# Will this change to a Trainium2 kernel pass its check?

The kernel runs 3 model parts in a row (wavlm, owsm, tinymoe) on the 8 cores of one Trainium2 chip. It is written with Tile and Bass and kept as a source tree under src/, which a build step joins into one file. The check builds it, runs it in the instruction-level simulator with the race detector on, and compares the outputs with a reference. The source before the change passes.

## The change

~~~diff
--- a/src/common/conv.py
+++ b/src/common/conv.py
@@ -1,10 +1,12 @@
-from src.common.hw import ALU
+from src.common.hw import ACT, ALU
 from src.common.mm import mm
 def diagonals(cx, out, columns):
     for j, col in enumerate(columns):
-        cx.nc.vector.tensor_scalar(out[:, j, :], cx.consts.ident[:], col, None, ALU.mult)
         if j % 3 == 2:
+            cx.nc.scalar.activation(out[:, j, :], cx.consts.ident[:], ACT.Copy, scale=col)
             yield
+        else:
+            cx.nc.vector.tensor_scalar(out[:, j, :], cx.consts.ident[:], col, None, ALU.mult)
 def convolve(cx, ps, diag, shifted, start=True):
     taps = diag.shape[1]
     for j in range(taps):
--- a/src/common/norm.py
+++ b/src/common/norm.py
@@ -15,7 +15,7 @@
         self.plan, self.name = plan, name
     def get(self, part):
         return self.plan.fresh(self.name + part)
-def layer_norm(cx, tiles, z, order, count, out, bank, gain=None, bias=None):
+def layer_norm(cx, tiles, z, order, count, out, bank, gain=None, bias=None, parts=None):
     nc = cx.nc
     m, n = z.shape[1], z.shape[2]
     c, sq, r = tiles.get("_c"), tiles.get("_sq"), tiles.get("_r")
@@ -28,7 +28,10 @@
     column_sums(cx, ps[:, 0:n], [sq[:, t, :] for t in order])
     yield
     inverse_root(cx, r[:], ps[:, 0:n], count, cx.consts.eps[:, 0:1])
-    nc.vector.tensor_tensor(out if gain is None else c[:], c[:], over(r[:], m), ALU.mult)
+    dst = out if gain is None else c[:]
+    for first, end, done in parts or [(0, m, lambda: None)]:
+        nc.vector.tensor_tensor(dst[:, first:end, :], c[:, first:end, :], over(r[:], end - first), ALU.mult)
+        done()
     if gain is not None:
         for t in range(m):
             g, b = gain[:, t : t + 1], bias[:, t : t + 1]
--- a/src/owsm/cgmlp.py
+++ b/src/owsm/cgmlp.py
@@ -3,15 +3,19 @@
 from src.common.mm import mm, over
 from src.common.norm import centre, column_sums, inverse_root
 from src.owsm.config import MLP, PAD, SEEN, TOK
-from src.owsm.handover import seen
+from src.owsm.handover import PART, seen
 MINE = MLP // CORES
 def inputs(cx, t, banks):
-    for n, i in enumerate((2, 3, 0, 1)):
-        ps = cx.arena.bank(banks[n % len(banks)], "o_in")[:, 0:TOK]
-        for k in range(SEEN):
-            mm(cx, ps, t.win[:, k, i * P : (i + 1) * P], seen(t, k), start=k == 0, stop=k == SEEN - 1)
+    order = (2, 3, 0, 1)
+    ps = {i: cx.arena.bank(bank, "o_in")[:, 0:TOK] for i, bank in zip(order, banks)}
+    for half in range(2):
+        for i in order:
+            for k in range(PART * half, PART * (half + 1)):
+                mm(cx, ps[i], t.win[:, k, i * P : (i + 1) * P], seen(t, k), start=k == 0, stop=k == SEEN - 1)
+        yield
+    for i in order:
         out = t.val[:, i % 2, :] if i > 1 else t.gate[:, i, 1 : TOK + 1]
-        cx.nc.scalar.activation(out, ps, ACT.Gelu_apprx_tanh, bias=t.bias[:, i : i + 1], scale=1.0)
+        cx.nc.scalar.activation(out, ps[i], ACT.Gelu_apprx_tanh, bias=t.bias[:, i : i + 1], scale=1.0)
 def local_stats(cx, t, bank):
     nc = cx.nc
     sums = cx.arena.bank(bank, "o_vsum")[:, 0:TOK]
--- a/src/owsm/handover.py
+++ b/src/owsm/handover.py
@@ -1,5 +1,6 @@
 from src.common.norm import layer_norm
 from src.owsm.config import D, REPEAT, SEEN
+PART = SEEN // 2
 class Narrow:
     def __init__(self, tiles):
         self.tiles = tiles
@@ -7,9 +8,12 @@
         tile = self.tiles.get(part)
         return tile if part == "_r" else tile[:, 0:SEEN, :]
 def take_over(cx, t, y0T, bank):
-    yield from layer_norm(cx, Narrow(t.norm_x), y0T, REPEAT, D, t.xmine[:], bank)
-    out = t.xh[:].rearrange("p r f n -> p r (f n)")
-    cx.exchange.gather("o_x", out, t.xmine[:].rearrange("p f n -> p (f n)"), "R p f -> S p R f")
+    def send(half):
+        at = slice(PART * half, PART * (half + 1))
+        out = t.xh[:, :, at, :].rearrange("p r f n -> p r (f n)")
+        cx.exchange.gather(f"o_x{half}", out, t.xmine[:, at, :].rearrange("p f n -> p (f n)"), "R p f -> S p R f")
+    parts = [(PART * h, PART * (h + 1), lambda h=h: send(h)) for h in range(2)]
+    yield from layer_norm(cx, Narrow(t.norm_x), y0T, REPEAT, D, t.xmine[:], bank, parts=parts)
 def seen(t, k):
     return t.xh[:, :, k, :]
 
--- a/src/owsm/merge.py
+++ b/src/owsm/merge.py
@@ -13,8 +13,10 @@
 def attention_branch(cx, t, bank):
     return branch(cx, t, bank, t.bo_rows, tiles_of(t, WO, KT // 2), [t.mixes[:, r] for r in range(KT)], 0)
 def gated_branch(cx, t, bank):
-    inputs = [t.gateds[:, r, f] for r in range(KT) for f in range(2)]
-    return branch(cx, t, bank, t.bout_rows, tiles_of(t, WOUT, KT // 2), inputs, HALF)
+    order = [(r, f) for f in range(2) for r in range(KT)]
+    weights = tiles_of(t, WOUT, KT // 2)
+    inputs = [t.gateds[:, r, f] for r, f in order]
+    return branch(cx, t, bank, t.bout_rows, [weights[2 * r + f] for r, f in order], inputs, HALF)
 def smooth(cx, t, branch_no, bank):
     first = branch_no * HALF
     ps = cx.arena.bank(bank, "o_smooth")[:, 0 : HALF * 2 * OWN].rearrange("p (m u n) -> p m u n", m=HALF, u=2)
--- a/src/owsm/mlp.py
+++ b/src/owsm/mlp.py
@@ -34,5 +34,6 @@
 def store(cx, t):
     rows = cx.outs[1][:, :]
     cx.nc.sync.dma_start(out=rows[0:OWN], in_=t.y1[:])
-    cx.nc.sync.dma_start(out=rows[OWN:].rearrange("(c n) d -> c n d", n=OWN), in_=t.y1_all, cond=cx.pid < 1)
+    out = rows[OWN:].rearrange("(c n) d -> n c d", n=OWN)
+    cx.nc.sync.dma_start(out=out, in_=t.y1_all.rearrange("c n d -> n c d"), cond=cx.pid < 1)
 
--- a/src/owsm/windows.py
+++ b/src/owsm/windows.py
@@ -13,10 +13,9 @@
     fill((v, v, v), t.sendm[:], t.parts[:, 0, :])
     out, src = (x[:].rearrange("p r u n -> p r (u n)") for x in (t.mixes, t.sendm))
     cx.exchange.scatter("o_mix", out, src, "R p S f -> S p R f")
-def send_gated(cx, t):
+def send_gated(cx, t, f):
     v, a = cx.nc.vector.tensor_copy, cx.nc.scalar.copy
-    for f in range(2):
-        fill((v, v, v) if f else (a, v, v), t.sendg[:, :, f], t.parts[:, 1 + f, :])
-    out, src = (x[:].rearrange("p r f u n -> p r (f u n)") for x in (t.gateds, t.sendg))
-    cx.exchange.scatter("o_gated", out, src, "R p S f -> S p R f")
+    fill((a, v, v), t.sendg[:, :, f], t.parts[:, 1 + f, :])
+    out, src = (x[:, :, f].rearrange("p r u n -> p r (u n)") for x in (t.gateds, t.sendg))
+    cx.exchange.scatter(f"o_gated{f}", out, src, "R p S f -> S p R f")
 
--- a/src/schedule.py
+++ b/src/schedule.py
@@ -33,7 +33,7 @@
 from src.wavlm.plan import make_plan as w_plan
 ORDERED = {getattr(mybir.EngineType, e) for e in ("PE", "Activation", "DVE", "SP")}
 TRANSFERS = ["w_mix", "w_ffn1_x", "w_ffn1_y", "w_ffn0_x", "w_ffn0_y", "w_y1", "w_y0"]
-TRANSFERS += ["o_x", "o_stats", "o_mix", "o_gated", "o_merge", "o_ffn_x", "o_ffn_y", "o_y1", "t_x", "t_parts"]
+TRANSFERS += ["o_x0", "o_x1", "o_stats", "o_mix", "o_gated0", "o_gated1", "o_merge", "o_ffn_x", "o_ffn_y", "o_y1", "t_x", "t_parts"]
 def run(tc, ins, outs):
     with tc.manual_schedule(engines=ORDERED):
         cx = Ctx(tc, ins, outs)
@@ -70,8 +70,10 @@
     w.pack.turn(7)
     w_qkv.two_heads(cx, w)
     w_qkv.third_head(cx, w)
+    attention = w_attend.attend(cx, w)
+    step(attention)
     w_qkv.values(cx, w)
-    finish(w_attend.attend(cx, w))
+    finish(attention)
     w_attend.send_mix(cx, w)
     w_load.turn_own(cx, w)
     warm(cx, 7, 14)
@@ -87,6 +89,7 @@
     f1 = w_ffn.make_ffn(cx, w, 1, ((0, 5), (6, 7)), (4, 3))
     f1.give_tokens()
     finish(f1.ups(0), zero)
+    prepared = o_prep.prepare(cx, o, 3)
     use(cx, "gelu")
     f1.activate(0)
     f0 = w_ffn.make_ffn(cx, w, 0, ((1, 2), (6, 7)), (2, 3))
@@ -96,7 +99,7 @@
     step(ups)
     cx.stream.after(cx.last_mm)
     o_load.load_qkv(cx, o)
-    finish(ups)
+    finish(ups, prepared)
     f1.activate(1)
     use(cx, "exp")
     finish(f1.downs(1))
@@ -108,7 +111,6 @@
     cx.stream.after(cx.last_mm)
     o_load.load_branches(cx, o)
     t_load.load_past(cx, t, "keys")
-    finish(o_prep.prepare(cx, o, 5))
     weave(last, ups)
     weave(o_hand.take_over(cx, o, w.y0T[:, :, W_OWN + PART :], 0), ups)
     finish(ups)
@@ -124,36 +126,39 @@
     finish(f0.downs(0))
     f0.park(w.parked)
     finish(o_prep.fold_qkv(cx, o, 5))
-    o_cgmlp.inputs(cx, o, (6, 7))
+    finish(o_cgmlp.inputs(cx, o, (6, 7, 0, 1)))
     cx.stream.after(cx.last_mm)
     o_load.load_merge(cx, o)
     o_load.load_ffn(cx, o)
     use(cx, "exp")
-    o_attend.queries_keys(cx, o, (0, 1))
-    weave(o_cgmlp.local_stats(cx, o, 4), o_attend.values(cx, o, (3, 5)))
+    o_attend.queries_keys(cx, o, (2, 3))
+    weave(o_cgmlp.local_stats(cx, o, 4), o_attend.values(cx, o, (5, 6)))
     attention, norm = o_attend.attend(cx, o, 5), o_cgmlp.norm_values(cx, o, (6, 7))
     finish(attention)
     o_win.send_mix(cx, o)
     finish(norm)
-    finish(o_cgmlp.gate(cx, o, (6, 7)))
-    o_win.send_gated(cx, o)
+    cx.stream.after(cx.last_mm)
+    t_load.load_past(cx, t, "vals")
+    gate = o_cgmlp.gate(cx, o, (6, 7))
+    for f in range(2):
+        step(gate)
+        o_win.send_gated(cx, o, f)
+    finish(o_merge.attention_branch(cx, o, 0))
+    o_merge.smooth(cx, o, 0, 1)
     keys = t_load.turn_keys(cx, t, (0, 1))
     last = w_ffn.last_norm(cx, w, 0, f0, 3)
     weave(last, keys)
-    finish(w_finish.turn_back(cx, w, 1, 4), w_finish.turn_back(cx, w, 0, 5))
-    finish(keys)
-    finish(o_merge.attention_branch(cx, o, 0))
-    o_merge.smooth(cx, o, 0, 1)
     gated = o_merge.gated_branch(cx, o, 2)
     step(gated)
     cx.stream.after(cx.last_mm)
-    t_load.load_past(cx, t, "vals")
     t_load.load_weights(cx, t)
     t_load.load_out(cx, t)
     finish(gated)
     o_merge.smooth(cx, o, 1, 3)
     ready = t_load.prepare(cx, t, (0, 1))
-    weave(o_merge.merge(cx, o, own, (4, 5)), ready)
+    merge = o_merge.merge(cx, o, own, (4, 5))
+    step(merge)
+    finish(w_finish.turn_back(cx, w, 1, 6), w_finish.turn_back(cx, w, 0, 7), keys, merge)
     weave(o_mlp.norm(cx, o, 4), ready)
     use(cx, "silu")
     f = o_mlp.make_ffn(cx, o, ((2,), (3,)), (6, 7))
@@ -182,5 +187,5 @@
     t_finish.project_out(cx, t)
     warm(cx, 7, 12)
     o_mlp.store(cx, o)
-    t_finish.add_up(cx, t, o.y1[0:SEQ, :])
+    t_finish.add_up(cx, t, o.y1T[:, :, 0:SEQ])
 
--- a/src/tinymoe/finish.py
+++ b/src/tinymoe/finish.py
@@ -1,20 +1,28 @@
-from src.common.hw import ALU, P
-from src.common.mm import mm
-from src.tinymoe.config import D, SEQ
+from src.common.hw import BF, CORES, P
+from src.common.mm import add_tiles, mm, transpose_tiles
+from src.tinymoe.config import KT, SEEN, SEQ
 def project_out(cx, t):
-    for n in range(3):
-        at = slice(512 * n, 512 * (n + 1))
-        ps = cx.arena.bank(n, "t_out")[0:SEQ, :]
-        mm(cx, ps, t.mixT2[:], t.wo2[:, at], start=True)
-        mm(cx, ps, t.mixT1[:], t.wo1[:, at], stop=True)
-        (cx.nc.vector.tensor_copy if n % 2 else cx.nc.scalar.copy)(t.parts[0:SEQ, at], ps)
+    ps = cx.arena.bank(0, "t_out")[:, 0 : KT * SEQ].rearrange("p (m n) -> p m n", m=KT)
+    for m in range(KT):
+        at = slice(P * m, P * (m + 1))
+        mm(cx, ps[:, m], t.wo2[:, at], t.mixT2[:], start=m == 0)
+        mm(cx, ps[:, m], t.wo1[:, at], t.mixT1[:], stop=True)
+    cx.nc.vector.tensor_copy(t.parts[:, 0], ps)
     whole = t.parts[:]
-    cx.exchange.to_root("t_parts", whole, lambda r: whole[SEQ * r : SEQ * (r + 1), :], t.parts[0:SEQ, :])
+    cx.exchange.to_root("t_parts", whole, lambda r: whole[:, r], t.parts[:, 0])
 def add_up(cx, t, x):
-    for n in range(3):
-        at = slice(512 * n, 512 * (n + 1))
-        ps = cx.arena.bank(3 + n, "t_sum")[0:SEQ, :]
-        mm(cx, ps, t.sel[:], t.parts[:, at], start=True, stop=True)
-        cx.nc.vector.tensor_tensor(t.y2[:, at], ps, x[:, 512 * (n % 2) : 512 * (n % 2) + 512], ALU.add)
-        cx.nc.sync.dma_start(out=cx.outs[2][:, at], in_=t.y2[:, at])
+    nc = cx.nc
+    ps = cx.arena.bank(1, "t_sum")[:, 0 : KT * SEQ].rearrange("p (m n) -> p m n", m=KT)
+    for r in range(CORES):
+        mm(cx, ps, cx.consts.ident[:], t.parts[:, r], start=r == 0)
+    add_tiles(cx, ps[:, 0:SEEN], x)
+    add_tiles(cx, ps[:, SEEN:KT], x[:, 0 : KT - SEEN], stop=True)
+    nc.vector.tensor_copy(t.y2T[:], ps)
+    halves = KT // 2
+    for h in range(2):
+        rows = cx.arena.bank(2 + h, "t_y2_ps", BF)
+        transpose_tiles(cx, [rows[0:SEQ, i * P : (i + 1) * P] for i in range(halves)], [t.y2T[:, h * halves + i] for i in range(halves)])
+        at = slice(h * halves * P, (h + 1) * halves * P)
+        (nc.vector.tensor_copy if h else nc.scalar.copy)(t.y2[:, at], rows[0:SEQ, 0 : halves * P])
+        nc.sync.dma_start(out=cx.outs[2][:, at], in_=t.y2[:, at])
 
--- a/src/tinymoe/load.py
+++ b/src/tinymoe/load.py
@@ -33,7 +33,6 @@
     ident = cx.consts.ident[0:ROWS, 0:ROWS].rearrange("p (b g) -> p b g", g=GROUP)
     with nc.allow_low_precision("sums of zeros and a one"):
         nc.vector.tensor_reduce(t.mine[:, 0:SEQ], ident, AX.X, ALU.add)
-        nc.vector.tensor_reduce(t.sel[:], cx.consts.ident[:].rearrange("p (r b) -> p b r", b=SEQ), AX.X, ALU.add)
     nc.gpsimd.memset(t.qz[:], 0.0)
     yield
     gains = t.vec.all("g_a")
--- a/src/tinymoe/plan.py
+++ b/src/tinymoe/plan.py
@@ -15,7 +15,6 @@
         wo2=([P, D], BF),
         wo1=([HD, D], BF),
         qz=([P, PAIRS, ROWS], BF),
-        sel=([P, SEQ], BF),
         h=([P, SEEN, SEQ], BF),
         sq=([P, SEEN, SEQ], BF),
         r=([P, SEQ], F32),
@@ -31,9 +30,9 @@
         mixT1=([HD, SEQ], BF),
         mx=([ROWS, 2], F32),
     )
-    t.put(Book("own"), y2=([SEQ, D], BF))
+    t.put(Book("own"), y2=([SEQ, D], BF), y2T=([P, KT, SEQ], BF))
     book = Book("swap", swap_start)
-    t.put(book, hall=([P, CORES, SEEN, SEQ], BF), parts=([P, D], BF))
+    t.put(book, hall=([P, CORES, SEEN, SEQ], BF), parts=([P, CORES, KT, SEQ], BF))
     book = cx.const_book
     t.put(book, cos=([SEQ, 4, HALF], F32), sin=([SEQ, 4, HALF], F32), turn=([SEQ, 2, HALF], BF), mine=([ROWS, P], BF))
     t.__dict__["vec"] = Pack(cx, book, "tvec", 12)
--- a/src/wavlm/finish.py
+++ b/src/wavlm/finish.py
@@ -16,6 +16,7 @@
     q.dma_start(out=head[0:PART], in_=t.y0[0:PART, b, :])
     q.dma_start(out=tail[0:TAIL], in_=t.y0[PART:OWN, b, :])
     root = cx.pid < 1
-    q.dma_start(out=head[PART:].rearrange("(c n) d -> c n d", n=PART), in_=t.y0_all[b][:, 0:PART, :], cond=root)
-    q.dma_start(out=tail[TAIL:].rearrange("(c n) d -> c n d", n=TAIL), in_=t.y0_all[b][:, PART:OWN, :], cond=root)
+    for out, n, at in ((head[PART:], PART, slice(0, PART)), (tail[TAIL:], TAIL, slice(PART, OWN))):
+        src = t.y0_all[b][:, at, :].rearrange("c n d -> n c d")
+        q.dma_start(out=out.rearrange("(c n) d -> n c d", n=n), in_=src, cond=root)
 
--- a/src/wavlm/qkv.py
+++ b/src/wavlm/qkv.py
@@ -14,6 +14,8 @@
     return ps
 def two_heads(cx, t):
     pack = t.pack
+    for s, w in enumerate((t.wq, t.wk)):
+        cx.nc.vector.tensor_copy(t.wqk2[:, :, 64 * s : 64 * s + 64], w[:, :, P:W])
     ps = contract(cx, t, 4, "w_q01", t.wq)
     put_queries(cx, t.q0[0:64], ps[0:64], pack.col("b_q")[0:64])
     put_queries(cx, t.q1[64:128], ps[64:128], pack.col("b_q")[64:128])
@@ -21,14 +23,12 @@
     cx.nc.scalar.activation(t.k01[:], ps[:], ACT.Identity, bias=pack.col("b_k"), scale=1.0)
 def third_head(cx, t):
     pack = t.pack
-    for s, w in enumerate((t.wq, t.wk)):
-        cx.nc.vector.tensor_copy(t.wqk2[:, :, 64 * s : 64 * s + 64], w[:, :, P:W])
     ps = contract(cx, t, 6, "w_qk2", t.wqk2)
     put_queries(cx, t.q2[0:64], ps[0:64], pack.col("b_q", 1)[0:64])
     cx.nc.scalar.activation(t.k2[0:64], ps[64:128, :], ACT.Identity, bias=pack.col("b_k", 1)[0:64], scale=1.0)
 def values(cx, t):
     for i in range(QT):
-        ps = cx.arena.bank(7, "w_v")
+        ps = cx.arena.bank(6 + i % 2, "w_v")
         for k in range(KT):
             mm(cx, ps[:, 0:W], t.xT[:, k, i * P : (i + 1) * P], t.wv[:, k, :], start=k == 0)
         mm(cx, ps[:, 0:W], cx.consts.ones[:], t.bv[:], stop=True)
~~~

## Review

The diff reorders src/schedule.py heavily: prepare moves earlier, cgmlp inputs takes banks 6, 7, 0 and 1, and merge and turn_back are interleaved. Which steps and which PSUM banks stand around these moves in the old schedule, from the w_attend step to the end of the file?

~~~text
$ cat -n src/schedule.py | sed -n '36,115p'
36	TRANSFERS += ["o_x", "o_stats", "o_mix", "o_gated", "o_merge", "o_ffn_x", "o_ffn_y", "o_y1", "t_x", "t_parts"]
37	def run(tc, ins, outs):
38	    with tc.manual_schedule(engines=ORDERED):
39	        cx = Ctx(tc, ins, outs)
40	        w = w_plan(cx)
41	        o = o_plan(cx, w.swap_end, w.after_out, w.after_y0)
42	        t = t_plan(cx, o.swap_end)
43	        open_exchange(cx, w, o, t)
44	        f0 = wavlm(cx, w, o, t)
45	        ready = owsm(cx, w, o, t, f0)
46	        tinymoe(cx, w, o, t, ready)
47	    cx.close()
48	def open_exchange(cx, w, o, t):
49	    dram = cx.nc.dram_tensor
50	    y0 = [dram(f"y0_block{b}", [CORES - 1, W_OWN, W_D], BF) for b in range(2)]
51	    w.__dict__["y0_all"] = [y[:, :, :] for y in y0]
52	    o.__dict__["y1_all"] = dram("y1_rows", [CORES - 1, O_OWN, O_D], BF)[:, :, :]
53	    cx.nc.gpsimd.memset(t.parts[:], 0.0)
54	    tiles = [w.got, w.peer0, w.peer1, w.back0, w.back1, o.xh, o.stats, o.mixes, o.gateds, o.back, o.hpeer, o.fback, t.hall, t.parts]
55	    cx.exchange = Exchange(cx, [x[:] for x in tiles] + w.y0_all + [o.y1_all], TRANSFERS)
56	def wavlm(cx, w, o, t):
57	    warm(cx, 7, 10)
58	    w_load.load_inputs(cx, w)
59	    w_load.clear(cx, w)
60	    w_load.load_vectors(cx, w)
61	    w_load.load_bias(cx, w)
62	    use(cx, "exp")
63	    w_load.load_own(cx, w)
64	    w_load.load_weights(cx, w)
65	    w_load.load_rows(cx, w)
66	    o_load.load_vectors(cx, o)
67	    t_load.load_vectors(cx, t)
68	    o_prep.clear(cx, o)
69	    w_load.turn_tokens(cx, w)
70	    w.pack.turn(7)
71	    w_qkv.two_heads(cx, w)
72	    w_qkv.third_head(cx, w)
73	    w_qkv.values(cx, w)
74	    finish(w_attend.attend(cx, w))
75	    w_attend.send_mix(cx, w)
76	    w_load.turn_own(cx, w)
77	    warm(cx, 7, 14)
78	    cx.stream.after(w_attend.take_mix(cx, w))
79	    o_load.load_first(cx, o)
80	    o_load.load_bias(cx, o)
81	    one, zero = w_out.out_proj(cx, w, 1, 3, 4), w_out.out_proj(cx, w, 0, 1, 2)
82	    step(one, 3)
83	    step(zero)
84	    step(one)
85	    step(zero)
86	    finish(one)
87	    f1 = w_ffn.make_ffn(cx, w, 1, ((0, 5), (6, 7)), (4, 3))
88	    f1.give_tokens()
89	    finish(f1.ups(0), zero)
90	    use(cx, "gelu")
91	    f1.activate(0)
92	    f0 = w_ffn.make_ffn(cx, w, 0, ((1, 2), (6, 7)), (2, 3))
93	    f0.give_tokens()
94	    ups = f1.ups(1)
95	    finish(f0.ups(0))
96	    step(ups)
97	    cx.stream.after(cx.last_mm)
98	    o_load.load_qkv(cx, o)
99	    finish(ups)
100	    f1.activate(1)
101	    use(cx, "exp")
102	    finish(f1.downs(1))
103	    f1.give_sums()
104	    finish(f1.downs(0))
105	    ups = f0.ups(1)
106	    last = w_ffn.last_norm(cx, w, 1, f1, 0)
107	    step(last)
108	    cx.stream.after(cx.last_mm)
109	    o_load.load_branches(cx, o)
110	    t_load.load_past(cx, t, "keys")
111	    finish(o_prep.prepare(cx, o, 5))
112	    weave(last, ups)
113	    weave(o_hand.take_over(cx, o, w.y0T[:, :, W_OWN + PART :], 0), ups)
114	    finish(ups)
115	    return f0
~~~

The result gave the wavlm half up to line 115: t.parts is cleared at line 53 and handed to Exchange at lines 54-55, and prepare stands at line 111 after load_branches at 109. It did not show the owsm half. Which banks and steps stand around inputs, gate, the merge and turn_back in the rest of src/schedule.py?

~~~text
$ cat -n src/schedule.py | sed -n '1,35p'
1	from concourse import mybir
2	from src.common.ctx import Ctx
3	from src.common.exchange import Exchange
4	from src.common.hw import BF, CORES
5	from src.common.tables import use
6	from src.common.weave import finish, step, warm, weave
7	from src.owsm import attend as o_attend
8	from src.owsm import cgmlp as o_cgmlp
9	from src.owsm import handover as o_hand
10	from src.owsm import load as o_load
11	from src.owsm import merge as o_merge
12	from src.owsm import mlp as o_mlp
13	from src.owsm import prepare as o_prep
14	from src.owsm import windows as o_win
15	from src.owsm.config import D as O_D
16	from src.owsm.config import OWN as O_OWN
17	from src.owsm.plan import make_plan as o_plan
18	from src.tinymoe import attend as t_attend
19	from src.tinymoe import finish as t_finish
20	from src.tinymoe import load as t_load
21	from src.tinymoe import qkv as t_qkv
22	from src.tinymoe.config import SEQ
23	from src.tinymoe.plan import make_plan as t_plan
24	from src.wavlm import attend as w_attend
25	from src.wavlm import ffn as w_ffn
26	from src.wavlm import finish as w_finish
27	from src.wavlm import load as w_load
28	from src.wavlm import out_proj as w_out
29	from src.wavlm import qkv as w_qkv
30	from src.wavlm.config import D as W_D
31	from src.wavlm.config import OWN as W_OWN
32	from src.wavlm.config import PART
33	from src.wavlm.plan import make_plan as w_plan
34	ORDERED = {getattr(mybir.EngineType, e) for e in ("PE", "Activation", "DVE", "SP")}
35	TRANSFERS = ["w_mix", "w_ffn1_x", "w_ffn1_y", "w_ffn0_x", "w_ffn0_y", "w_y1", "w_y0"]
~~~

The first listing gave the wavlm half up to line 115 of src/schedule.py, with prepare at line 111 after load_branches at line 109; lines 1-35 hold imports and names, so the owsm half is still not shown. Which banks and steps stand around inputs, gate, the merge and turn_back from line 116 to the end?

~~~text
$ cat -n src/schedule.py | sed -n '116,190p'
116	def owsm(cx, w, o, t, f0):
117	    own = w.y0T[:, :, W_OWN + PART :]
118	    use(cx, "gelu")
119	    f0.activate(0)
120	    f0.activate(1)
121	    finish(o_prep.fold_inputs(cx, o, 4))
122	    finish(f0.downs(1))
123	    f0.give_sums()
124	    finish(f0.downs(0))
125	    f0.park(w.parked)
126	    finish(o_prep.fold_qkv(cx, o, 5))
127	    o_cgmlp.inputs(cx, o, (6, 7))
128	    cx.stream.after(cx.last_mm)
129	    o_load.load_merge(cx, o)
130	    o_load.load_ffn(cx, o)
131	    use(cx, "exp")
132	    o_attend.queries_keys(cx, o, (0, 1))
133	    weave(o_cgmlp.local_stats(cx, o, 4), o_attend.values(cx, o, (3, 5)))
134	    attention, norm = o_attend.attend(cx, o, 5), o_cgmlp.norm_values(cx, o, (6, 7))
135	    finish(attention)
136	    o_win.send_mix(cx, o)
137	    finish(norm)
138	    finish(o_cgmlp.gate(cx, o, (6, 7)))
139	    o_win.send_gated(cx, o)
140	    keys = t_load.turn_keys(cx, t, (0, 1))
141	    last = w_ffn.last_norm(cx, w, 0, f0, 3)
142	    weave(last, keys)
143	    finish(w_finish.turn_back(cx, w, 1, 4), w_finish.turn_back(cx, w, 0, 5))
144	    finish(keys)
145	    finish(o_merge.attention_branch(cx, o, 0))
146	    o_merge.smooth(cx, o, 0, 1)
147	    gated = o_merge.gated_branch(cx, o, 2)
148	    step(gated)
149	    cx.stream.after(cx.last_mm)
150	    t_load.load_past(cx, t, "vals")
151	    t_load.load_weights(cx, t)
152	    t_load.load_out(cx, t)
153	    finish(gated)
154	    o_merge.smooth(cx, o, 1, 3)
155	    ready = t_load.prepare(cx, t, (0, 1))
156	    weave(o_merge.merge(cx, o, own, (4, 5)), ready)
157	    weave(o_mlp.norm(cx, o, 4), ready)
158	    use(cx, "silu")
159	    f = o_mlp.make_ffn(cx, o, ((2,), (3,)), (6, 7))
160	    f.give_tokens()
161	    finish(f.ups(0))
162	    f.activate(0)
163	    step(ready, 3)
164	    finish(f.ups(1))
165	    f.activate(1)
166	    finish(f.downs(1))
167	    f.give_sums()
168	    use(cx, "exp")
169	    finish(f.downs(0))
170	    step(ready, 3)
171	    cx.nc.scalar.copy(o.y1T[:], f.finish())
172	    w_finish.store(cx, w, 1)
173	    w_finish.store(cx, w, 0)
174	    return ready
175	def tinymoe(cx, w, o, t, ready):
176	    t_qkv.norm_input(cx, t, o.y1T[:, :, 0:SEQ])
177	    o_mlp.turn_back(cx, o, 6)
178	    finish(ready)
179	    warm(cx, 7, 12)
180	    t_qkv.project_new(cx, t)
181	    t_attend.attend(cx, t)
182	    t_finish.project_out(cx, t)
183	    warm(cx, 7, 12)
184	    o_mlp.store(cx, o)
185	    t_finish.add_up(cx, t, o.y1[0:SEQ, :])
~~~

The result showed attention_branch on bank 0 and smooth on bank 1 after keys on banks 0 and 1 was finished; the diff puts keys behind both and leaves its rest until after step(merge). Also open are prepare before load_branches and t.parts at a new shape. When do branch, smooth and merge last read banks 0 and 1, and what does gated_branch read?

~~~text
$ cat -n src/owsm/merge.py | sed -n '1,70p'
1	from src.common.conv import convolve
2	from src.common.hw import P
3	from src.common.mm import add_tiles, bias_rows, mm, project, run
4	from src.owsm.config import HALF, KT, OWN, WIDE
5	from src.owsm.plan import MERGE, WO, WOUT
6	def tiles_of(t, names, per):
7	    return [getattr(t, n)[:, k, :] for n in names for k in range(per)]
8	def branch(cx, t, bank, rows, weights, inputs, first):
9	    ps = cx.arena.bank(bank, "o_branch")[:, 0 : HALF * 2 * WIDE].rearrange("p (m u n) -> p m u n", m=HALF, u=2)
10	    mm(cx, ps, rows[:], t.edge[:], start=True)
11	    yield from project(cx, ps, weights, inputs, HALF, each=16)
12	    cx.nc.scalar.copy(t.pair[:, first : first + HALF], ps)
13	def attention_branch(cx, t, bank):
14	    return branch(cx, t, bank, t.bo_rows, tiles_of(t, WO, KT // 2), [t.mixes[:, r] for r in range(KT)], 0)
15	def gated_branch(cx, t, bank):
16	    inputs = [t.gateds[:, r, f] for r in range(KT) for f in range(2)]
17	    return branch(cx, t, bank, t.bout_rows, tiles_of(t, WOUT, KT // 2), inputs, HALF)
18	def smooth(cx, t, branch_no, bank):
19	    first = branch_no * HALF
20	    ps = cx.arena.bank(bank, "o_smooth")[:, 0 : HALF * 2 * OWN].rearrange("p (m u n) -> p m u n", m=HALF, u=2)
21	    for i in range(HALF):
22	        convolve(cx, ps[:, i], t.mdiag[:, first + i], lambda j: t.pair[:, first + i, :, j : j + OWN], start=i == 0)
23	    cx.nc.vector.tensor_copy(t.m[:, first : first + HALF], ps)
24	def merge(cx, t, xown, banks):
25	    weights = tiles_of(t, MERGE, HALF)
26	    ps = cx.arena.bank(banks[0], "o_merge")[:, 0 : KT * OWN].rearrange("p (m n) -> p m n", m=KT)
27	    run(project(cx, ps, weights, [t.m[:, k, 1, :] for k in range(KT)], KT, first=True))
28	    cx.nc.vector.tensor_copy(t.part[:], ps)
29	    cx.exchange.swap("o_merge", t.back[:], t.part[:])
30	    ps = cx.arena.bank(banks[1], "o_merge")[:, 0 : KT * OWN].rearrange("p (m n) -> p m n", m=KT)
31	    bias_rows(cx, ps, t.mb_rows, 0, KT, OWN)
32	    add_tiles(cx, ps[:, 0:6, :], xown)
33	    add_tiles(cx, ps[:, 6:8, :], xown[:, 0:2, :])
34	    run(project(cx, ps, weights, [t.m[:, k, 0, :] for k in range(KT)], KT, last=False))
35	    yield
36	    add_tiles(cx, ps, t.back[:], stop=True)
37	    cx.nc.scalar.copy(t.x2[:], ps)
~~~

Lines 20-23 and 12 close banks 0 and 1 in program order before keys begins, and step(merge) stops at line 35 with bank 5 open; the lines did not show what keys and load_past touch. From the moved load_past and keys of the diff: which tiles do load_past, turn_keys and prepare in src/tinymoe/load.py write, on which engine?

~~~text
$ cat -n src/tinymoe/load.py | sed -n '1,75p'
1	from src.common.hw import ALU, AX, BF, P
2	from src.common.mm import transpose_tiles
3	from src.tinymoe.config import GROUP, HALF, HD, KT, PAIRS, PAST, QW, ROWS, SCALE, SEEN, SEQ, ST
4	def load_vectors(cx, t):
5	    t.vec.add("g_a", cx.ins["tinymoe_g_a"][:])
6	    loads = list(t.vec.loads)
7	    for i, key in enumerate(("cos", "sin")):
8	        loads.append((t.turn[:, i, :], cx.ins["tinymoe_" + key][:, :].to_broadcast([SEQ, HALF])))
9	    cx.stream.load([t.vec.tiles.rows[:], t.turn[:]], loads)
10	def load_past(cx, t, name):
11	    past = cx.ins[f"tinymoe_{name[0]}_past"][:, :, :, :].rearrange("b o (p s) e -> p (b o) (s e)", p=P)
12	    tile = getattr(t, name)
13	    flat = tile[:].rearrange("p b s e -> p b (s e)")
14	    cx.stream.load([tile[:]], [(flat[:, b : b + 4, :], past[:, b : b + 4, :]) for b in range(0, SEQ, 4)])
15	def load_weights(cx, t):
16	    pairs, at = [], 0
17	    for key, n in (("q", QW), ("k", HD), ("v", HD)):
18	        w = cx.ins["tinymoe_w_" + key][:, :].rearrange("(k p) n -> p k n", p=P)
19	        pairs += [(t.w[:, k : k + 6, at : at + n], w[:, k : k + 6, :]) for k in (0, 6)]
20	        at += n
21	    cx.stream.load([t.w[:]], pairs)
22	def load_out(cx, t):
23	    wo = cx.ins["tinymoe_w_o"]
24	    cx.stream.load([t.wo2[:], t.wo1[:]], [(t.wo2[:], wo[0:P, :]), (t.wo1[:], wo[P:QW, :])])
25	def prepare(cx, t, banks):
26	    nc = cx.nc
27	    t.vec.turn(banks[0])
28	    for i, tile in enumerate((t.cos, t.sin)):
29	        for j in range(4):
30	            nc.vector.tensor_scalar(tile[:, j, :], t.turn[:, i, :], SCALE if j < GROUP else 1.0, None, ALU.mult)
31	    yield
32	    nc.gpsimd.memset(t.mine[:], 0.0)
33	    ident = cx.consts.ident[0:ROWS, 0:ROWS].rearrange("p (b g) -> p b g", g=GROUP)
34	    with nc.allow_low_precision("sums of zeros and a one"):
35	        nc.vector.tensor_reduce(t.mine[:, 0:SEQ], ident, AX.X, ALU.add)
36	        nc.vector.tensor_reduce(t.sel[:], cx.consts.ident[:].rearrange("p (r b) -> p b r", b=SEQ), AX.X, ALU.add)
37	    nc.gpsimd.memset(t.qz[:], 0.0)
38	    yield
39	    gains = t.vec.all("g_a")
40	    for k in range(KT):
41	        nc.vector.tensor_scalar(t.w[:, k, :], t.w[:, k, :], gains[:, k : k + 1], None, ALU.mult)
42	        if k % 4 == 3:
43	            yield
44	    nc.vector.tensor_tensor(t.w[:, 0:4, :], t.w[:, 0:4, :], t.w[:, SEEN:KT, :], ALU.add)
45	    yield
46	def turn_keys(cx, t, banks):
47	    for p in range(PAIRS):
48	        ps = cx.arena.bank(banks[p % 2], "t_keysT_ps", BF)
49	        for half in range(2):
50	            out = ps[64 * half : 64 * half + 64]
51	            transpose_tiles(cx, [out[:, s * P : (s + 1) * P] for s in range(ST)], [t.keys[:, 2 * p + half, s, :] for s in range(ST)])
52	        (cx.nc.vector.tensor_copy if p % 2 else cx.nc.scalar.copy)(t.keysT[:, p, 0:PAST], ps[:, 0:PAST])
53	        yield
~~~

Lines 46-53 showed that each keys step copies its bank before it yields, and line 14 that load_past is a cx.stream.load into one tile; placement was not shown. The diff changes cx.arena.bank callers and plan books. How does src/common/arena.py open and release banks and place book tiles?

~~~text
$ cat -n src/common/arena.py | sed -n '1,75p'
1	from contextlib import ExitStack
2	from dataclasses import dataclass
3	from concourse import bass
4	from src.common.hw import BANK, F32, P, size_of
5	KB = 1024
6	SIZES = {
7	    "const": 9.5,
8	    "swap": 24.25,
9	    "attn": 54,
10	    "ffn": 37,
11	    "work": 22,
12	    "mid": 46,
13	    "own": 15.25,
14	}
15	REGIONS, _at = {}, 0
16	for _name, _kb in SIZES.items():
17	    REGIONS[_name] = (int(_at * KB), int(_kb * KB))
18	    _at += _kb
19	class Book:
20	    def __init__(self, region, start=0):
21	        self.base, self.size = REGIONS[region]
22	        self.at, self.region = start, region
23	    def take(self, shape, dtype):
24	        n = size_of(dtype)
25	        for d in shape[1:]:
26	            n *= d
27	        n = -(-n // 32) * 32
28	        here = self.at
29	        self.at += n
30	        assert self.at <= self.size, f"region {self.region}: {self.at} of {self.size} bytes"
31	        return self.base + here
32	@dataclass
33	class Slot:
34	    offset: int
35	    shape: tuple
36	    dtype: object
37	class Arena:
38	    def __init__(self, tc):
39	        self.tc, self.stack = tc, ExitStack()
40	        self.sbuf = self.stack.enter_context(tc.tile_pool(name="arena", bufs=1))
41	        self.psum = self.stack.enter_context(tc.tile_pool(name="banks", bufs=1, space=bass.MemoryType.PSUM))
42	    def tile(self, slot, name):
43	        return self.sbuf.tile(list(slot.shape), slot.dtype, name=name, offset=slot.offset)
44	    def bank(self, i, name, dtype=F32, banks=1):
45	        cols = banks * BANK // size_of(dtype)
46	        return self.psum.tile([P, cols], dtype, name=name, offset=i * BANK)
47	    def close(self):
48	        self.stack.close()
49	class Plan:
50	    def __init__(self, arena, prefix):
51	        self.__dict__.update(arena=arena, prefix=prefix, slots={})
52	    def put(self, book, **tiles):
53	        for name, (shape, dtype) in tiles.items():
54	            self.slots[name] = Slot(book.take(shape, dtype), shape, dtype)
55	    def fresh(self, name):
56	        return self.arena.tile(self.slots[name], self.prefix + name)
57	    def __getattr__(self, name):
58	        if name not in self.slots:
59	            raise AttributeError(name)
60	        self.__dict__[name] = self.fresh(name)
61	        return self.__dict__[name]
~~~

Lines 57-61 showed that a plan tile opens at its first attribute access at a fixed book offset, so an earlier load_past, prepare or y2T opens its bytes earlier; line 31 gives the base. The result did not show the o slots. At which book offsets do the owsm tiles lie?

~~~text
$ cat -n src/owsm/plan.py | sed -n '1,80p'
1	from src.common.arena import Book, Plan
2	from src.common.hw import BF, CORES, F32, P
3	from src.common.norm import NormTiles
4	from src.common.pack import Pack
5	from src.owsm.config import D, HALF, HEADS, HID, KT, MERGE_TAPS, OWN, PAD, QT, SEEN, SPAN, TAPS, TOK, WIDE
6	WO = ["wo0", "wo1"]
7	WOUT = ["wout0", "wout1", "wout2", "wout3"]
8	MERGE = ["merge0", "merge1"]
9	UP = ["up0", "up1"]
10	DOWN = ["down0", "down1"]
11	def make_plan(cx, swap_start, attn_start, work_start):
12	    t = Plan(cx.arena, "o_")
13	    keep = t.__dict__.__setitem__
14	    book = Book("mid")
15	    t.put(
16	        book,
17	        wqkv=([P, KT, 3 * P], BF),
18	        win=([P, KT, 4 * P], BF),
19	        toep=([P, HEADS, SPAN], BF),
20	        xmine=([P, SEEN, OWN], BF),
21	        q0=([P, TOK], BF),
22	        q1=([P, TOK], BF),
23	        k=([P, TOK], BF),
24	        vT=([P, TOK], BF),
25	        v=([P, QT, P], BF),
26	        gate=([P, 2, TOK + 2], BF),
27	        val=([P, 2, TOK], BF),
28	        dev=([P, 2, TOK], BF),
29	        root=([P, TOK], F32),
30	        norm=([P, 2, TOK + 2 * PAD], BF),
31	        diag=([P, 2, TAPS, P], BF),
32	        parts=([P, 3, TOK + 2], BF),
33	    )
34	    t.put(book, **{f"prob{i}": ([P, TOK], BF) for i in range(3)})
35	    t.put(book, **{f"probT{i}": ([P, QT, P], BF) for i in range(3)})
36	    t.put(Book("attn", attn_start), toep32=([32, HEADS, SPAN + 96], BF))
37	    book = Book("attn", attn_start)
38	    t.put(book, **{n: ([P, KT // 2, D // 2], BF) for n in WO + WOUT})
39	    t.put(book, **{n: ([P, HALF, D], BF) for n in MERGE})
40	    book = Book("ffn")
41	    t.put(book, **{n: ([P, KT // 2, HID // 2], BF) for n in UP})
42	    t.put(book, **{n: ([P, KT // 2, D], BF) for n in DOWN})
43	    book = Book("own")
44	    t.put(
45	        book,
46	        mdiag=([P, 2 * HALF, MERGE_TAPS, P], BF),
47	        part=([P, KT, OWN], BF),
48	        x2=([P, KT, OWN], BF),
49	        h=([P, KT, OWN], BF),
50	        hid=([P, KT, 2, OWN], BF),
51	        fpart=([P, KT, OWN], BF),
52	        y1T=([P, KT, OWN], BF),
53	    )
54	    keep("norm_x", NormTiles(t, book, "nx", KT, OWN))
55	    t.put(book, y1=([OWN, D], BF))
56	    t.put(Book("own", 2 * HALF * MERGE_TAPS * P * 2), stat=([1, 2, TOK], F32))
57	    book = Book("work", work_start)
58	    t.put(
59	        book,
60	        sendm=([P, CORES, 2, WIDE], BF),
61	        sendg=([P, CORES, 2, 2, WIDE], BF),
62	        pair=([P, 2 * HALF, 2, WIDE], BF),
63	        m=([P, 2 * HALF, 2, OWN], BF),
64	    )
65	    book = Book("swap", swap_start)
66	    t.put(
67	        book,
68	        xh=([P, CORES, SEEN, OWN], BF),
69	        stats=([CORES, 2, TOK], F32),
70	        mixes=([P, CORES, 2, WIDE], BF),
71	        gateds=([P, CORES, 2, 2, WIDE], BF),
72	        back=([P, KT, OWN], BF),
73	        hpeer=([P, KT, OWN], BF),
74	        fback=([P, KT, OWN], BF),
75	    )
76	    keep("swap_end", book.at)
77	    book = cx.const_book
78	    t.put(
79	        book,
80	        bias=([P, 7], F32),
~~~

The result gave the owsm books: diag, parts and gate in mid, mdiag first in own, wo, wout and merge in attn, sendm and sendg in work. The diff loads vals before gate, drops sel and adds y2T. In which books and after which tiles does src/tinymoe/plan.py place vals, keysT, w, y2T and parts?

~~~text
$ cat -n src/tinymoe/plan.py | sed -n '1,50p'
1	from src.common.arena import Book, Plan
2	from src.common.hw import BF, CORES, F32, P
3	from src.common.pack import Pack
4	from src.tinymoe.config import D, HALF, HD, KT, PAIRS, PAST, ROWS, SEEN, SEQ, ST, W
5	def make_plan(cx, swap_start):
6	    t = Plan(cx.arena, "t_")
7	    t.put(Book("attn"), keys=([P, SEQ, ST, HD], BF))
8	    book = Book("mid")
9	    t.put(book, vals=([P, SEQ, ST, HD], BF))
10	    book = Book("mid", 14 * 1024)
11	    t.put(
12	        book,
13	        keysT=([P, PAIRS, PAST + 2], BF),
14	        w=([P, KT, W], BF),
15	        wo2=([P, D], BF),
16	        wo1=([HD, D], BF),
17	        qz=([P, PAIRS, ROWS], BF),
18	        sel=([P, SEQ], BF),
19	        h=([P, SEEN, SEQ], BF),
20	        sq=([P, SEEN, SEQ], BF),
21	        r=([P, SEQ], F32),
22	        rot=([SEQ, 4, 2, HD], BF),
23	        t0=([SEQ, 4, HALF], F32),
24	        t1=([SEQ, 4, HALF], F32),
25	        vnew=([SEQ, HD], BF),
26	        prob=([ROWS, PAST + 2], BF),
27	        pnew=([ROWS, 1], F32),
28	        ext=([ROWS, P], BF),
29	        probT=([P, ST + 1, ROWS], BF),
30	        mixT2=([P, SEQ], BF),
31	        mixT1=([HD, SEQ], BF),
32	        mx=([ROWS, 2], F32),
33	    )
34	    t.put(Book("own"), y2=([SEQ, D], BF))
35	    book = Book("swap", swap_start)
36	    t.put(book, hall=([P, CORES, SEEN, SEQ], BF), parts=([P, D], BF))
37	    book = cx.const_book
38	    t.put(book, cos=([SEQ, 4, HALF], F32), sin=([SEQ, 4, HALF], F32), turn=([SEQ, 2, HALF], BF), mine=([ROWS, P], BF))
39	    t.__dict__["vec"] = Pack(cx, book, "tvec", 12)
40	    return t
~~~

Lines 8-9 put vals at mid offset 0 and lines 10-13 keysT from 14 times 1024, so vals reaches wqkv and win; both were listed first in mid. The exchange of the diff is open: o_x and o_gated split in two, and the turn_back transfers follow o_merge. How does src/common/exchange.py assign, count and order semaphores and queues?

~~~text
$ cat -n src/common/exchange.py | sed -n '1,80p'
1	from contextlib import ExitStack
2	from concourse import mybir
3	from src.common.hw import ALL, CORES
4	from src.common.routes import ARMS, rank, route
5	POOL = [mybir.EngineType.Pool]
6	class Exchange:
7	    def __init__(self, cx, buffers, names):
8	        self.cx, self.stack = cx, ExitStack()
9	        self.handle = self.stack.enter_context(cx.tc.collective(replica_groups=ALL, sems=len(names), shared_outs=buffers))
10	        self.sem = dict(zip(names, self.handle.sems))
11	    def _broadcast(self, name, out, in_, **pattern):
12	        c = self.handle
13	        inc = c.remote_dma_broadcast_einops(out, in_, remote_sem=self.sem[name], **pattern)
14	        c.wait_inc(self.sem[name], inc, acquire=[out])
15	    def gather(self, name, out, in_, pattern):
16	        self._broadcast(name, out, in_, repeat=pattern)
17	    def scatter(self, name, out, in_, pattern):
18	        self._broadcast(name, out, in_, rearrange=pattern)
19	    def swap(self, name, out, in_):
20	        c = self.handle
21	        for arm in self.cx.tc.SwitchCoreId(POOL, n=ARMS):
22	            r = route(arm, rank(arm) ^ 1)
23	            c.remote_dma(out, in_, remote_sem=self.sem[name], pid=r.pid, routing_id=r.routing_id, dma_engine_mask=r.dma_engine_mask)
24	            c.wait_inc(self.sem[name], r.engines, acquire=[out])
25	    def to_root(self, name, whole, slot, in_):
26	        c = self.handle
27	        for arm in self.cx.tc.SwitchCoreId(POOL, n=ARMS):
28	            me = rank(arm)
29	            if me:
30	                r = route(arm, 0)
31	                c.remote_dma(
32	                    slot(me), in_, remote_sem=self.sem[name], pid=r.pid, routing_id=r.routing_id, dma_engine_mask=r.dma_engine_mask
33	                )
34	            else:
35	                inc = sum(route(other, 0).engines for other in neighbours(arm))
36	                c.wait_inc(self.sem[name], inc, acquire=[whole])
37	    def close(self):
38	        self.stack.close()
39	class Other:
40	    def __init__(self, logical):
41	        self.logical = logical
42	def neighbours(arm):
43	    base = arm.logical - rank(arm)
44	    return [Other(base + r) for r in range(CORES) if r != rank(arm)]
~~~

Lines 9-14 and 21-36 gave one semaphore per name, in the broadcasts and swap a send followed by its own wait, in to_root sends by the other ranks and a wait at rank 0, and no shared count; the split names therefore stay apart. Still open from the diff's banks: values on 6 and 7 after step(attention), queries_keys on 2 and 3 after park, prepare on 3. Which banks do the wavlm steps and the ffn hold, and what does park release?

~~~text
$ grep -rnE 'park|def (downs|give_sums|attend|last_norm|prepare|weave|finish|step)\b|arena\.bank\(.*(w_|self|ffn)|self\.(down|ps|acc|total)[a-z_]* ?=|Book\("(mid|own|work|attn|ffn)"|diagonals\(' src
src/tinymoe/plan.py:7:    t.put(Book("attn"), keys=([P, SEQ, ST, HD], BF))
src/tinymoe/plan.py:8:    book = Book("mid")
src/tinymoe/plan.py:10:    book = Book("mid", 14 * 1024)
src/tinymoe/plan.py:34:    t.put(Book("own"), y2=([SEQ, D], BF))
src/tinymoe/attend.py:5:def attend(cx, t):
src/tinymoe/load.py:25:def prepare(cx, t, banks):
src/wavlm/plan.py:10:    book = Book("attn")
src/wavlm/plan.py:44:    book = Book("mid")
src/wavlm/plan.py:47:    book = Book("ffn")
src/wavlm/plan.py:50:    book = Book("work")
src/wavlm/plan.py:65:    t.put(book, parked=([P, KT, OWN], F32))
src/wavlm/finish.py:5:    ps = cx.arena.bank(bank, "w_y0_ps", BF)
src/wavlm/ffn.py:26:def last_norm(cx, t, b, f, norm_bank):
src/wavlm/ffn.py:28:    if f.parked is None:
src/wavlm/ffn.py:31:        f.finish_parked(post[:])
src/wavlm/out_proj.py:5:    ps = cx.arena.bank(bank, "w_y")[:, 0 : KT * OWN].rearrange("p (m n) -> p m n", m=KT)
src/wavlm/attend.py:13:            self.bank = cx.arena.bank(5 + i // 2, "w_mix")
src/wavlm/attend.py:45:def attend(cx, t):
src/wavlm/attend.py:51:    ps = cx.arena.bank(0, "w_mixT_ps", BF)
src/wavlm/load.py:58:        ps = cx.arena.bank(i, "w_xT_ps", BF)
src/wavlm/load.py:63:    ps = cx.arena.bank(7, "w_ownT_ps", BF)
src/wavlm/qkv.py:31:        ps = cx.arena.bank(7, "w_v")
src/schedule.py:125:    f0.park(w.parked)
src/common/pair_ffn.py:24:    parked: Any = None
src/common/pair_ffn.py:36:            bank = self.cx.arena.bank(self.up_banks[side][g], self.name + "_up")
src/common/pair_ffn.py:45:    def downs(self, side, each=24):
src/common/pair_ffn.py:47:        bank = self.cx.arena.bank(self.down_banks[side], self.name + "_down")
src/common/pair_ffn.py:55:    def give_sums(self):
src/common/pair_ffn.py:58:    def park(self, tile):
src/common/pair_ffn.py:60:        self.parked = tile
src/common/pair_ffn.py:61:    def finish_parked(self, out):
src/common/pair_ffn.py:62:        self.cx.nc.vector.tensor_tensor(out, self.parked[:], self.back[:], ALU.add)
src/common/pair_ffn.py:63:    def finish(self):
src/common/arena.py:41:        self.psum = self.stack.enter_context(tc.tile_pool(name="banks", bufs=1, space=bass.MemoryType.PSUM))
src/common/pack.py:23:        ps = self.cx.arena.bank(bank, self.name + "_ps", BF)
src/common/weave.py:3:def step(stage, chunks=1):
src/common/weave.py:6:def finish(*stages):
src/common/weave.py:10:def weave(main, *fillers):
src/common/conv.py:3:def diagonals(cx, out, columns):
src/owsm/plan.py:14:    book = Book("mid")
(50 lines in all)
~~~

Lines 58-62 of src/common/pair_ffn.py and 28-31 of src/wavlm/ffn.py show a parked f0 finishing from the tile, not from bank 2. Line 13 of src/wavlm/attend.py opens w_mix on bank 5 + i // 2, against values on 6 and 7 after step(attention). What has attend opened or read at its first yield?

~~~text
$ cat -n src/wavlm/attend.py | sed -n '1,66p'
1	from src.common.attention import Strip, soften
2	from src.common.hw import ALU, BF, P
3	from src.common.mm import mm, spread, transpose_tiles
4	from src.wavlm.config import BLOCK, HD, HEADS, PART, QT, W
5	class Mixer:
6	    def __init__(self, cx, t):
7	        self.cx, self.t, self.n = cx, t, 0
8	    def add(self, probT):
9	        cx, t = self.cx, self.t
10	        i, h = divmod(self.n, HEADS)
11	        self.n += 1
12	        if i % 2 == 0 and h == 0:
13	            self.bank = cx.arena.bank(5 + i // 2, "w_mix")
14	        at = i % 2 * W
15	        for c in range(QT):
16	            out = self.bank[:, at + h * HD : at + (h + 1) * HD]
17	            mm(cx, out, probT[:, c, :], t.v[:, c, h * HD : (h + 1) * HD], start=at + h + c == 0, stop=c == QT - 1)
18	        if h == HEADS - 1:
19	            sums = t.sm[:, HEADS * i : HEADS * (i + 1)]
20	            cx.nc.vector.reciprocal(sums, sums)
21	            src = self.bank[:, at : at + W].rearrange("p (h e) -> p h e", h=HEADS)
22	            dst = t.send[:, i, :].rearrange("p (h e) -> p h e", h=HEADS)
23	            cx.nc.vector.tensor_tensor(dst, src, spread(sums, HD), ALU.mult)
24	def strips(cx, t):
25	    mixer = Mixer(cx, t)
26	    out = []
27	    for i in range(QT):
28	        for h in range(HEADS):
29	            n = i * HEADS + h
30	            span = 2 * PART - PART * (i - 1)
31	            out.append(
32	                Strip(
33	                    q=(t.q0, t.q1, t.q2)[h][:, i * P : (i + 1) * P],
34	                    k=(t.k2 if h == 2 else t.k01)[:],
35	                    bias=t.tail[:, h, span : span + BLOCK] if i else t.head[:, h, :],
36	                    negmax=t.mx[:, n : n + 1],
37	                    total=t.sm[:, n : n + 1],
38	                    prob=lambda n=n: t.fresh(f"prob{n % 3}"),
39	                    probT=lambda n=n: t.fresh(f"probT{n % 3}")[:],
40	                    mix=mixer.add,
41	                    on_act=n % 2 == 1,
42	                )
43	            )
44	    return out
45	def attend(cx, t):
46	    yield from soften(cx, strips(cx, t), (0, 1, 2), (3, 4))
47	def send_mix(cx, t):
48	    out, src = (x[:].rearrange("p i f -> p (i f)") for x in (t.got, t.send))
49	    cx.exchange.scatter("w_mix", out, src, "R (S n) f -> S (R n) f")
50	def take_mix(cx, t):
51	    ps = cx.arena.bank(0, "w_mixT_ps", BF)
52	    two, one = ps[:, 0:BLOCK], ps[0:64, BLOCK : 2 * BLOCK]
53	    first = transpose_tiles(cx, [two[:, i * P : (i + 1) * P] for i in range(QT)], [t.got[:, i, 0:P] for i in range(QT)])
54	    transpose_tiles(cx, [one[:, i * P : (i + 1) * P] for i in range(QT)], [t.got[:, i, P:W] for i in range(QT)])
55	    cx.nc.vector.tensor_copy(t.mixT2[:].rearrange("p i n -> p (i n)"), two)
56	    src = one.rearrange("p (i b j n) -> p i b j n", i=QT, b=2, j=4)
57	    for half in range(2):
58	        for b in range(2):
59	            dst = t.mixT1[64 * half : 64 * half + 64, :, b]
60	            (cx.nc.scalar.copy if b else cx.nc.vector.tensor_copy)(dst, src[:, :, b, 2 * half : 2 * half + 2, :])
61	    return first
~~~

Lines 45-46 pass all strips to soften with banks 0-2 and 3-4; lines 8-17 read t.v and open bank 5 only in mixer.add, so the lines did not show whether the first yield precedes it. Also open from the diff: what prepare and diagonals read, and scale=col with ACT.Copy. Where do soften call mix and yield, and what feeds diagonals?

~~~text
$ grep -rnE 'diagonals\(|ACT\.Copy|\.mix\(|\.probT\(|def (soften|prepare|clear|fold_)|in (range\(len\(|enumerate\()?strips|strips\[|^        yield$|\.turn\(|scale=[a-z]+\.?[a-z]*[,)\[]|t\.(m?diag)\b' src
src/tinymoe/load.py:25:def prepare(cx, t, banks):
src/tinymoe/load.py:27:    t.vec.turn(banks[0])
src/tinymoe/load.py:53:        yield
src/wavlm/load.py:7:def clear(cx, t):
src/schedule.py:70:    w.pack.turn(7)
src/common/norm.py:36:                nc.scalar.activation(out[:, t, :], c[:, t, :], ACT.Identity, bias=b, scale=g)
src/common/conv.py:3:def diagonals(cx, out, columns):
src/common/attention.py:37:    s.t = s.probT()
src/common/attention.py:40:def soften(cx, strips, score_banks, turn_banks):
src/common/attention.py:44:        score(cx, strips[i], score_banks[i % banks])
src/common/attention.py:45:    maxima(cx, strips[0])
src/common/attention.py:47:        maxima(cx, strips[1])
src/common/attention.py:48:    exponentials(cx, strips[0])
src/common/attention.py:51:            maxima(cx, strips[i + 2])
src/common/attention.py:53:            exponentials(cx, strips[i + 1])
src/common/attention.py:54:        yield
src/common/attention.py:55:        turn(cx, strips[i], turn_banks[i % len(turn_banks)])
src/common/attention.py:57:            score(cx, strips[i + AHEAD], score_banks[(i + AHEAD) % banks])
src/common/attention.py:59:            strips[i - 1].mix(strips[i - 1].t)
src/common/attention.py:60:    strips[-1].mix(strips[-1].t)
src/owsm/cgmlp.py:50:        convolve(cx, ps, t.diag[:, f], lambda j: t.norm[:, f, j : j + TOK])
src/owsm/cgmlp.py:53:        yield
src/owsm/merge.py:22:        convolve(cx, ps[:, i], t.mdiag[:, first + i], lambda j: t.pair[:, first + i, :, j : j + OWN], start=i == 0)
src/owsm/prepare.py:5:def clear(cx, t):
src/owsm/prepare.py:11:def prepare(cx, t, bank):
src/owsm/prepare.py:13:    t.vec.turn(bank)
src/owsm/prepare.py:14:    t.tapvec.turn(bank)
src/owsm/prepare.py:21:        yield from diagonals(cx, t.diag[:, f], [t.tapvec.col("taps", 2 * j + f) for j in range(TAPS)])
src/owsm/prepare.py:26:            yield from diagonals(cx, t.mdiag[:, branch * HALF + f], [t.tapvec.col(f"merge{j}{branch}", f) for j in range(MERGE_TAPS)])
src/owsm/prepare.py:44:def fold_inputs(cx, t, bank):
src/owsm/prepare.py:46:def fold_qkv(cx, t, bank):
~~~

The last lines showed that soften yields at line 54 of src/common/attention.py before turn at 55 and mix at 59, and that prepare starts from packed vectors and feeds diagonals from tapvec. Lines 15-19 of prepare, the wavlm offsets, layer_norm's readers and ACT.Copy with a tile scale stay unread. Does the changed kernel pass the check?

## Verdict

1. The change splits o_x and o_gated, moves prepare, values, vals, keys and turn_back, and sums tinymoe parts transposed.
2. Exchange lines 9-14 give each name its own semaphore and put its wait behind its send, so the split counts stay apart.
3. PSUM: soften yields at attention.py:54 before mix at 59; mixer.add opens bank 5 and reads t.v there, so values on 6 and 7 comes first. f0 finishes from parked (pair_ffn.py:58-62), which likely frees bank 2 for queries_keys.
4. Weightiest risk: keys on banks 0 and 1 beside the held merge. smooth and branch drain their banks at merge.py:23 and 12; turn_keys copies at line 52 before it yields at 53. step(merge) holds bank 5 at line 35, while turn_back now takes 6 and 7. No shared bank, no cycle.
5. SBUF: vals at mid 0 overlays wqkv and win, whose projections precede it in the schedule; keysT from 14 KB opens after send_gated. y2T shares own with mdiag, consumed by smooth. parts keeps its byte size, and Exchange receives the tile cleared at schedule.py:53.
6. gate yields at cgmlp.py:53 after convolve at line 50, so each send_gated likely finds its half written.
7. Open: the wavlm offsets under the earlier diag, the rest of prepare, ACT.Copy with a tile scale, and stop flags in add_up. They weigh less than the closed points; the likely outcome is a pass.

Forecast: passes.

## The check

~~~text
tile_stack_wavlm_owsm_tinymoe.py: 42 modules, 1743 lines
Relative error of output 0 in the simulator: 5.339e-03
Relative error of output 1 in the simulator: 7.684e-03
Relative error of output 2 in the simulator: 8.363e-03
1 passed
~~~

## What the pass rests on

The check passed with output errors of 5.339e-03, 7.684e-03 and 8.363e-03. The weightiest risk named was keys on banks 0 and 1 beside the held merge; the same point has merge holding bank 5 across its yield while turn_back runs on banks 6 and 7. What do the Tile pages say happens when a new tile opens over one that later instructions still use?

~~~text
$ grep -rnE 'overlap|waiting for tile slot|releas.*(slot|tile)' docs
(library or docs, not printed)
~~~

The check passed, and point 4 of the verdict also has merge holding bank 5 across its yield at line 35 while turn_back runs on banks 6 and 7. In which order does finish drive its stages, so that turn_back opens its bank before merge resumes?

~~~text
$ cat -n src/common/weave.py | sed -n '1,25p'
1	from src.common.hw import P
2	from src.common.mm import mm
3	def step(stage, chunks=1):
4	    for _ in range(chunks):
5	        next(stage, None)
6	def finish(*stages):
7	    for stage in stages:
8	        for _ in stage:
9	            pass
10	def weave(main, *fillers):
11	    queue = list(fillers)
12	    for _ in main:
13	        while queue:
14	            try:
15	                next(queue[0])
16	                break
17	            except StopIteration:
18	                queue.pop(0)
19	def warm(cx, bank, n):
20	    ps = cx.arena.bank(bank, "warm")
21	    z = cx.consts.zeros
22	    for _ in range(n):
23	        mm(cx, ps[:], z[:, 0:P], z[:], start=True, stop=True)
~~~

Lines 6-9 of src/common/weave.py drive stages one after another, so turn_back completes before merge resumes. The docs search pointed to docs/trainium-docs/programming-models/02-tile.md line 48, on tiles placed by hand. What happens there when an earlier overlapping tile is used after the new one is written?

~~~text
$ cat -n docs/trainium-docs/programming-models/02-tile.md | sed -n '44,60p'
(library or docs, not printed)
~~~

Lines 6-9 of src/common/weave.py drive the stages of finish one after another, so turn_back completes before merge resumes. The diff calls turn_back with banks 6 and 7. Which engines write and read its bank in src/wavlm/finish.py?

~~~text
$ cat -n src/wavlm/finish.py | sed -n '1,26p'
1	from src.common.hw import BF, CORES
2	from src.common.mm import transpose_tiles
3	from src.wavlm.config import BLOCK, D, KT, OWN, PART, TAIL
4	def turn_back(cx, t, b, bank):
5	    ps = cx.arena.bank(bank, "w_y0_ps", BF)
6	    at = slice(b * OWN, (b + 1) * OWN)
7	    transpose_tiles(cx, [ps[0:OWN, k * 128 : (k + 1) * 128] for k in range(KT)], [t.y0T[:, k, at] for k in range(KT)])
8	    yield
9	    cx.nc.vector.tensor_copy(t.y0[:, b, :], ps[0:OWN, 0:D])
10	    whole = t.y0_all[b]
11	    cx.exchange.to_root(f"w_y{b}", whole, lambda r: whole[r - 1], t.y0[:, b, :])
12	def store(cx, t, b):
13	    rows = cx.outs[0][BLOCK * b : BLOCK * (b + 1), :]
14	    head, tail = rows[0 : CORES * PART], rows[CORES * PART :]
15	    q = cx.nc.sync
16	    q.dma_start(out=head[0:PART], in_=t.y0[0:PART, b, :])
17	    q.dma_start(out=tail[0:TAIL], in_=t.y0[PART:OWN, b, :])
18	    root = cx.pid < 1
19	    for out, n, at in ((head[PART:], PART, slice(0, PART)), (tail[TAIL:], TAIL, slice(PART, OWN))):
20	        src = t.y0_all[b][:, at, :].rearrange("c n d -> n c d")
21	        q.dma_start(out=out.rearrange("(c n) d -> n c d", n=n), in_=src, cond=root)
~~~

Line 48 of the Tile page says of tiles placed with offset= that the first write to one waits for the last use of those already written at the same bytes, and lines 5-7 of src/wavlm/finish.py showed that turn_back transposes into its bank. Does moving one turn_back from bank 6 to bank 5 close a cycle?

step(merge) stops at src/owsm/merge.py line 35 with its second sum in bank 5, still to be extended by line 36 and read by line 37. The choice of bank 6 for turn_back keeps that sum off its bytes. With bank 5, the transposes of turn_back wait for the last use of the merge tile, while the matmul of line 36 stands behind them in the PE program order, and the last use, the scalar copy of line 37, comes after them in the sequential finish. The scheduler should find the wait cycle at the build.

~~~diff
--- a/src/schedule.py
+++ b/src/schedule.py
@@ -158,7 +158,7 @@
     ready = t_load.prepare(cx, t, (0, 1))
     merge = o_merge.merge(cx, o, own, (4, 5))
     step(merge)
-    finish(w_finish.turn_back(cx, w, 1, 6), w_finish.turn_back(cx, w, 0, 7), keys, merge)
+    finish(w_finish.turn_back(cx, w, 1, 5), w_finish.turn_back(cx, w, 0, 7), keys, merge)
     weave(o_mlp.norm(cx, o, 4), ready)
     use(cx, "silu")
     f = o_mlp.make_ffn(cx, o, ((2,), (3,)), (6, 7))
~~~

Deadlock at the build: Tile's scheduler reports a wait for a tile slot or release, with a w_y0_ps transpose waiting for the o_merge tile of bank 5; the 8 cores never run.

~~~text
tile_stack_wavlm_owsm_tinymoe.py: 42 modules, 1743 lines
E   concourse.bass_interp.DeadlockException: Deadlock detected!
E   Tile w_y0_ps_3659 (needed by I-3660, InstMatmult from src/common/mm.py:28) is waiting for a slot of tag 'offset=10240 bytes=2048 bufs=1 align_bytes=32' of pool 'banks' (bufs=1); all of that tag's slots are held by o_merge_3591.
E   If the tiles on a line above must be live at the same time, raise bufs= for their tag or give some of them another tag.
E   If tiles on the same bytes must be live at the same time, give one of them other bytes, for example with offset= or a larger ring window.
Core 0 deadlocked waiting for tile slot w_y0_ps_3659 (space=PSUM, bytes=262144, tag=Some("offset=10240 bytes=2048 bufs=1 align_bytes=32_banks_100")) in I-3660
(cores stuck: [0]; every core's waits and its program are in check.log)
1 failed
~~~

## Why

In src/schedule.py as changed, step(merge) leaves merge paused at line 35 of src/owsm/merge.py, with lines 36 and 37 still to use its o_merge tile in bank 5. finish in src/common/weave.py then drives both turn_back stages, on banks 6 and 7, to their end before merge resumes. Per docs/trainium-docs/programming-models/02-tile.md, line 48, the first write to a tile placed with offset= waits for the last use of those written earlier at its bytes. With one turn_back on bank 5, ahead of those two lines, the build deadlocked: w_y0_ps waited for the slot at offset 10240, held by o_merge. The runs isolate this bank choice alone, not the other moves. Here turn_back held where it finished before merge began or used other banks while merge was paused, and failed where it took the paused merge's bank.

Read before the verdict: src/schedule.py:36-115, src/schedule.py:1-35, src/schedule.py:116-190, src/owsm/merge.py:1-70, src/tinymoe/load.py:1-75, src/common/arena.py:1-75, src/owsm/plan.py:1-80, src/tinymoe/plan.py:1-50, src/common/exchange.py:1-80, src/wavlm/attend.py:1-66.
